# Will this change to a Trainium2 kernel pass its check?

The kernel runs 3 model parts in a row (gte, moonl, ernie) on the 8 cores of one Trainium2 chip. It is written with Tile and Bass and kept as a source tree under src/, which a build step joins into one file. The check builds it, runs it in the instruction-level simulator with the race detector on, and compares the outputs with a reference. The source before the change passes.

## The change

~~~diff
--- a/src/schedule.py
+++ b/src/schedule.py
@@ -36,13 +36,13 @@
     m_queries = m_loads.queries(k)
     items = g_loads.own(k) + m_queries[:6]
     items += [gate(s.s_mix, 2 * SENT)] + m_queries[6:] + m_loads.latent(k)
-    items += [gate(s.s_x1, 3 * SENT)] + out_w + gate_up[:4]
-    items += [gate(s.s_part, 3 * SENT), gate(s.gt, 4)] + gate_up[4:7] + keys[:3]
-    items += [gate(s.s_lat, 4 * SENT), gate(s.up, 4)] + gate_up[7:] + keys[3:]
-    items += [gate(s.mz, 1)] + down_w + e_loads.key_value_w(k) + [gate(s.vp, 4)] + values[:3]
+    items += [gate(s.s_x1, 3 * SENT)] + out_w + gate_up[:3]
+    items += [gate(s.s_part, 3 * SENT), gate(s.gt, 4)] + gate_up[3:6] + keys[:3]
+    items += [gate(s.s_lat, 4 * SENT), gate(s.up, 4)] + gate_up[6:] + keys[3:]
+    items += [gate(s.mz, 1)] + down_w + e_loads.key_value_w(k) + [gate(s.vp, 4)] + values[:2]
     quiet = [gate(s.s_mmix, SENT), gate(s.fh, 1)] + e_keys.gates(gate, s, 8) + queries[:2]
     quiet += e_keys.gates(gate, s, len(e_keys.GROUPS)) + queries[2:]
-    calm = [gate(s.s_h2, 3 * SENT), gate(s.s_f2, 4 * SENT)] + values[3:] + e_loads.out_w(k)
+    calm = [gate(s.s_h2, 3 * SENT), gate(s.s_f2, 4 * SENT)] + values[2:] + e_loads.out_w(k)
     return items, quiet, calm, e_loads.gate_w(k) + e_loads.up_w(k) + e_loads.down_w(k)
 def sp(k):
     nc, s = k.nc, k.s
~~~

## Review

The change moves two gate_up items and one values item behind later gates in src/schedule.py. The question for this read is how the lists gate_up, keys, values and queries are built, and which queue issues them.

~~~text
$ cat -n src/schedule.py | sed -n '1,80p'
1	from types import SimpleNamespace
2	from src.common import arena, attention, consts, params, sems, stream
3	from src.common import exchange, fill, warm
4	from src.common.exchange import FIRST_GOT, SENT
5	from src.ernie import attn as e_attn
6	from src.ernie import keys as e_keys
7	from src.ernie import loads as e_loads
8	from src.ernie import mlp as e_mlp
9	from src.ernie import oproj as e_oproj
10	from src.ernie import plan as e_plan
11	from src.ernie import qkv as e_qkv
12	from src.gte import attn as g_attn
13	from src.gte import loads as g_loads
14	from src.gte import mlp as g_mlp
15	from src.gte import oproj as g_oproj
16	from src.gte import plan as g_plan
17	from src.gte import qkv as g_qkv
18	from src.gte import rows as g_rows
19	from src.gte import side as g_side
20	from src.gte import turn as g_turn
21	from src.moonl import ahead as m_ahead
22	from src.moonl import attn as m_attn
23	from src.moonl import first as m_first
24	from src.moonl import inp as m_inp
25	from src.moonl import lift as m_lift
26	from src.moonl import loads as m_loads
27	from src.moonl import mlp as m_mlp
28	from src.moonl import oproj as m_oproj
29	from src.moonl import plan as m_plan
30	from src.moonl import proj as m_proj
31	from src.moonl import reorder as m_reorder
32	from src.moonl import rows as m_rows
33	def loads(k):
34	    s, gate = k.s, stream.gate
35	    out_w, gate_up, down_w, keys, queries, values = m_loads.out_w(k), m_loads.gate_up_w(k), m_loads.down_w(k), e_loads.keys(k), e_loads.queries(k), e_loads.values(k)
36	    m_queries = m_loads.queries(k)
37	    items = g_loads.own(k) + m_queries[:6]
38	    items += [gate(s.s_mix, 2 * SENT)] + m_queries[6:] + m_loads.latent(k)
39	    items += [gate(s.s_x1, 3 * SENT)] + out_w + gate_up[:4]
40	    items += [gate(s.s_part, 3 * SENT), gate(s.gt, 4)] + gate_up[4:7] + keys[:3]
41	    items += [gate(s.s_lat, 4 * SENT), gate(s.up, 4)] + gate_up[7:] + keys[3:]
42	    items += [gate(s.mz, 1)] + down_w + e_loads.key_value_w(k) + [gate(s.vp, 4)] + values[:3]
43	    quiet = [gate(s.s_mmix, SENT), gate(s.fh, 1)] + e_keys.gates(gate, s, 8) + queries[:2]
44	    quiet += e_keys.gates(gate, s, len(e_keys.GROUPS)) + queries[2:]
45	    calm = [gate(s.s_h2, 3 * SENT), gate(s.s_f2, 4 * SENT)] + values[3:] + e_loads.out_w(k)
46	    return items, quiet, calm, e_loads.gate_w(k) + e_loads.up_w(k) + e_loads.down_w(k)
47	def sp(k):
48	    nc, s = k.nc, k.s
49	    first = g_loads.inputs(k) + g_loads.out_w(k) + g_loads.gate_w(k) + g_loads.up_w(k) + g_loads.down_w(k)
50	    sizes = []
51	    stream.issue(k, first, sizes, bound=None)
52	    k.pid = nc.sync.partition_id()
53	    parts = loads(k)
54	    k.at = stream.places(first + [x for part in parts for x in part])
55	    for part, bound in zip(parts, (stream.FULL, stream.QUIET, stream.CALM, stream.SLOW)):
56	        stream.issue(k, part, sizes, bound)
57	    nc.sync.wait_ge(s.rw, 3)
58	    nc.sync.wait_ge(s.l0, 2 * FIRST_GOT)
59	    nc.sync.nop().then_inc(s.done0, 1)
60	def pool(k):
61	    nc, s = k.nc, k.s
62	    consts.pool(k)
63	    g_qkv.pool_fill(k)
64	    g_turn.pool(k)
65	    g_qkv.pool(k, k.g.wkh, k.g.wk, "wk")
66	    g_qkv.pool(k, k.g.wqh, k.g.wq, "wq")
67	    exchange.hello(k)
68	    consts.pool_loads(k)
69	    attention.pool(k, k.ga)
70	    g_attn.pool(k)
71	    g_oproj.pool(k)
72	    m_reorder.pool(k)
73	    m_first.pool_clear(k)
74	    g_mlp.pool(k)
75	    m_inp.pool(k)
76	    m_proj.pool(k)
77	    m_lift.pool(k)
78	    g_rows.pool(k)
79	    g_side.pool_parts(k)
80	    attention.pool(k, k.ma)
~~~

The first read showed that src/schedule.py hands each part of the loads to stream.issue with its own bound. The question for this read is how issue, places and gate in src/common/stream.py count bytes, waits and semaphores.

~~~text
$ cat -n src/common/stream.py | sed -n '1,80p'
1	from math import prod
2	from src.common.sems import RING
3	FULL, CALM, QUIET, SLOW = 3000 * 1024, 1600 * 1024, 1100 * 1024, 800 * 1024
4	def load(name, dst, src):
5	    return (name, dst, src)
6	def gate(sem, count):
7	    return (None, sem, count)
8	def places(items):
9	    at = {}
10	    for i, (name, _, _) in enumerate(x for x in items if x[0]):
11	        at.setdefault(name, []).append(i)
12	    return at
13	def issue(k, items, sizes, bound):
14	    sp, ring, waited = k.nc.sync, k.s.ring, -1
15	    for name, a, b in items:
16	        if name is None:
17	            sp.wait_ge(a, b)
18	            continue
19	        i, size, j = len(sizes), 2 * prod(a.shape), len(sizes)
20	        room = (bound or 2**40) - size
21	        while j > 0 and room >= sizes[j - 1]:
22	            j -= 1
23	            room -= sizes[j]
24	        for before in sorted({max(j - 1, waited), i - RING}):
25	            if before >= 0 and (before > waited or before == i - RING):
26	                sp.wait_ge(ring[before % RING], 16 * (before // RING + 1))
27	        waited = max(waited, j - 1)
28	        sp.dma_start(a, b).then_inc(ring[i % RING], 16)
29	        sizes.append(size)
30	def landed(k, engine, name):
31	    for i in k.at[name][-RING:]:
32	        engine.wait_ge(k.s.ring[i % RING], 16 * (i // RING + 1))
33	def pieces(name, dst, src, tiles):
34	    n = dst.shape[1]
35	    return [load(name, dst[:, t : min(t + tiles, n)], src[:, t : min(t + tiles, n)]) for t in range(0, n, tiles)]
36	def by_row(k, name):
37	    return k.ins[name][:, :].rearrange("(t p) n -> p t n", p=128)
~~~

In src/common/stream.py line 29 grows the sizes list per load, lines 24 to 27 wait on earlier loads, and lines 31 and 32 make a reader wait for the last RING loads of one name. The question for this read is which tiles and names the gate_up, out_w and down_w loads use.

~~~text
$ cat -n src/moonl/loads.py | sed -n '1,50p'
1	from concourse import bass
2	from src.common.stream import by_row, load, pieces
3	def queries(k):
4	    return pieces("mwq", k.m.wq9[:, 1:9].rearrange("p t j n -> p t (j n)"), by_row(k, "moonl_w_q"), 1)
5	def latent(k):
6	    m, ins = k.m, k.ins
7	    out = pieces("mwkv", m.wkv[:], by_row(k, "moonl_w_kv"), 8)
8	    lift = ins["moonl_w_lift"][:, :].rearrange("(t p) (r h x) -> r p t h x", p=128, h=2, r=8)[bass.ds(k.pid, 1)]
9	    out += [load("mlift", m.lift[:, t], lift[:, :, t].squeeze(0)) for t in range(2)]
10	    for j, name in enumerate(("cos", "sin")):
11	        out.append(load("mtab", m.tab[:, j, :], ins[f"moonl_{name}"][:, :].rearrange("(i r) d -> r i d", r=8)[bass.ds(k.pid, 1)].squeeze(0)))
12	    return out
13	def out_w(k):
14	    return pieces("mwo", k.m.mwo[:], by_row(k, "moonl_w_o"), 2)
15	def gate_up_w(k):
16	    return pieces("mwg", k.m.mwg[:], by_row(k, "moonl_w_gate"), 2) + pieces("mwu", k.m.mwu[:], by_row(k, "moonl_w_up"), 2)
17	def down_w(k):
18	    m, src = k.m, k.ins["moonl_w_down"]
19	    return pieces("mwd", m.mwd[:, 0:5], src[0:640, :].rearrange("(t p) n -> p t n", p=128), 2) + [load("mwd", m.mwd[64:128, 5], src[640:704, :])]
~~~

The gate_up list is pieces of two tiles each from k.m.mwg, then pieces from k.m.mwu. The question for this read is which tiles the ernie lists keys, queries and values fill, in how many pieces.

~~~text
$ cat -n src/ernie/loads.py | sed -n '1,50p'
1	from concourse import bass
2	from src.common.stream import by_row, load, pieces
3	def cache(k, name, dst, source):
4	    half = k.pid % 2
5	    src = k.ins[source][:, :, :, :].rearrange("(i c x) h (p t) d -> c x h i p t d", c=4, x=2, p=128)[bass.ds(k.pid // 2, 1)].squeeze(0)
6	    return [load(name, dst[:, 3 * j + i], src[bass.ds(core, 1), bass.ds(half, 1), i].squeeze(0).squeeze(0))
7	            for j, core in enumerate((half, 1 - half)) for i in range(3)]
8	def keys(k):
9	    out = cache(k, "kc", k.e.kc, "ernie_k_past")
10	    return out[:3] + [("kc2", dst, src) for _, dst, src in out[3:]]
11	def values(k):
12	    return cache(k, "vc", k.e.vc, "ernie_v_past")
13	def key_value_w(k):
14	    return pieces("ewk", k.e.ewk[:], by_row(k, "ernie_w_k"), 8) + pieces("ewv", k.e.ewv[:], by_row(k, "ernie_w_v"), 8)
15	def down_w(k):
16	    return pieces("ewd", k.e.ewd[:], by_row(k, "ernie_w_down"), 3)
17	def queries(k):
18	    return pieces("ewq", k.e.ewq[:], by_row(k, "ernie_w_q"), 2)
19	def out_w(k):
20	    return pieces("ewo", k.e.ewo[:], by_row(k, "ernie_w_o"), 2)
21	def gate_w(k):
22	    return pieces("ewg", k.e.ewg[:], by_row(k, "ernie_w_gate"), 4)
23	def up_w(k):
24	    return pieces("ewu", k.e.ewu[:], by_row(k, "ernie_w_up"), 4)
~~~

The keys list has three kc and three kc2 items and the values list six vc items, each filling one slice of k.e.kc or k.e.vc. The question for this look is who reads mwg, mwu, who waits for or sets s.gt, s.up, s_part and s_lat, and how RING is set.

~~~text
$ grep -rnE 'mwg|mwu|\bs\.gt\b|\bs\.up\b|s_part\b|s_lat\b|\bs\.mz\b|\bs\.vp\b|RING =|RING,' src
src/gte/side.py:21:    first_half(k, k.g.wg, 2, k.s.gt)
src/gte/side.py:23:    first_half(k, k.g.wu, 3, k.s.up)
src/gte/side.py:25:    k.nc.scalar.wait_ge(k.s.gt, len(CFG.GROUPS) + 1)
src/gte/side.py:29:    dve.wait_ge(s.up, len(CFG.GROUPS) + 1)
src/gte/mlp.py:62:        exchange.to_die(k, [(x, g.psum[:, x - 1], g.part[:, x - 1], arrived)], s.s_part)
src/gte/qkv.py:42:        last.then_inc(s.vp, 1)
src/gte/qkv.py:53:        act.wait_ge(s.vp, i + 1)
src/ernie/mlp.py:52:    k.nc.gpsimd.wait_ge(k.s.mz, 2)
src/moonl/proj.py:69:    for sem, sends in ((s.s_mix, 2), (s.s_x1, 3), (s.s_part, 3)):
src/moonl/proj.py:72:    exchange.to_all(k, m.krA[64:96], m.krT[64:96, :], s.xk, s.s_lat, "repeat", "R p f -> S p R f")
src/moonl/proj.py:74:    exchange.to_all(k, m.latA[:].rearrange("p r t n -> p r (t n)"), m.latT[:].rearrange("p t n -> p (t n)"), s.xl, s.s_lat, "repeat", "R p f -> S p R f")
src/moonl/proj.py:76:    exchange.to_all(k, m.qA[0:64], m.qn[:], s.xn, s.s_lat, "rearrange", "R (h d) S n -> S d R (h n)", h=2)
src/moonl/proj.py:78:    exchange.to_all(k, m.qA[64:96], m.qr[:].rearrange("p x h n -> p x (h n)"), s.xr, s.s_lat, "rearrange", "R (S d) x c -> S (x d) R c", d=16)
src/moonl/first.py:50:    k.nc.gpsimd.memset(k.m.mwd[:, 5], 0.0).then_inc(k.s.mz, 1)
src/moonl/first.py:51:    k.nc.gpsimd.memset(k.m.land1[:].bitcast(F32), 0.0).then_inc(k.s.mz, 1)
src/moonl/first.py:60:    for name in ("mwg", "mwu", "mwd"):
src/moonl/first.py:66:    half(k, m.mwg, 4)
src/moonl/first.py:68:    half(k, k.m.mwu, 5)
src/moonl/mlp.py:11:        yield from mlp.up_steps(k, CFG, m.h2[:], m.mwg, m.mwu, g, G0, 0, 1)
src/moonl/mlp.py:14:        yield from mlp.up_steps(k, CFG, m.h2[:], m.mwg, m.mwu, g, G0, 1)
src/moonl/mlp.py:15:    yield from mlp.up_steps(k, CFG, m.h2[:], m.mwg, m.mwu, 2, G0)
src/moonl/attn.py:49:    k.nc.gpsimd.wait_ge(k.s.s_lat, 4 * SENT)
src/moonl/plan.py:6:MLP = {**stack(W1, W2, ("mwd", (P, 6, 1024), BF)), **stack(W2, W3, ("mwg", (P, 8, 704), BF), ("mwu", (P, 8, 704), BF))}
src/moonl/lift.py:22:    last.then_inc(s.vp, 1)
src/moonl/lift.py:40:    dve.wait_ge(s.vp, 4)
src/moonl/loads.py:16:    return pieces("mwg", k.m.mwg[:], by_row(k, "moonl_w_gate"), 2) + pieces("mwu", k.m.mwu[:], by_row(k, "moonl_w_up"), 2)
src/schedule.py:40:    items += [gate(s.s_part, 3 * SENT), gate(s.gt, 4)] + gate_up[4:7] + keys[:3]
src/schedule.py:41:    items += [gate(s.s_lat, 4 * SENT), gate(s.up, 4)] + gate_up[7:] + keys[3:]
src/schedule.py:42:    items += [gate(s.mz, 1)] + down_w + e_loads.key_value_w(k) + [gate(s.vp, 4)] + values[:3]
src/common/mlp.py:14:    for w, ps, sem in ((wg, g % 2, s.gt), (wu, 2 + g % 2, s.up)):
src/common/mlp.py:26:    act.wait_ge(s.gt, g0 + g + 1)
src/common/mlp.py:33:    dve.wait_ge(s.up, g0 + g + 1)
src/common/sems.py:2:RING = 12
src/common/sems.py:14:    "s_mix", "s_x1", "s_part", "s_lat", "s_mmix", "s_h2", "s_mpart", "s_f2",
~~~

The look showed RING = 12 in src/common/sems.py line 2, eight gate_up pieces, four mwg and four mwu, which are read in src/moonl/first.py line 60 onward and src/moonl/mlp.py, and several gate setters. The question for this read is what the tensor engine does in src/moonl/first.py around the wait for mwg, mwu and mwd.

~~~text
$ cat -n src/moonl/first.py | sed -n '1,80p'
1	from src.common import exchange, warm
2	from src.common.consts import col
3	from src.common.exchange import GOT
4	from src.common.isa import ALU, BF, F32, cast, spread
5	from src.common.norms import TABLES, rms_act, rms_pe
6	from src.common.stream import landed
7	from src.ernie import keys
8	from src.gte import side
9	from src.moonl.config import CFG, FIRST, HIDDEN
10	from src.moonl import mlp
11	from src.moonl.inp import x
12	SLOT = (1, 0, 2, 3)
13	OWN = SLOT.index(0)
14	N = 8 * FIRST
15	COLS = len(SLOT) * FIRST
16	def normed(k):
17	    return k.m.hF[:, :, 0 : N // 2].bitcast(BF).rearrange("p b (t n) -> p b t n", t=8)
18	def residual(k):
19	    return k.m.hF[:, :, N // 2 : N // 2 + N]
20	def down(k):
21	    return k.bank.f32(6, 8 * COLS).rearrange("p (m b n) -> p b m n", m=8, b=len(SLOT))
22	def columns(ap):
23	    return ap.rearrange("p (t n) -> p t n", t=8)
24	def own(k):
25	    return columns(residual(k)[:, OWN])
26	def dve_residual(k, out):
27	    dve = k.nc.vector
28	    dve.wait_ge(k.s.fw, 5)
29	    for a, b in ((0, 6), (6, 8)):
30	        dve.tensor_tensor(own(k)[:, a:b], out[:, a:b, 0:FIRST], x(k, a, b - 1)[:, :, 0:FIRST], op=ALU.add).then_inc(k.s.fx, 1)
31	def act_norm(k):
32	    act, m, s = k.nc.scalar, k.m, k.s
33	    act.wait_ge(s.fx, 2)
34	    rms_act(k, 2, 1, own(k), columns(m.fsq[:]), m.frs[:], k.bank.f32(3, FIRST, at=480), 8, k.c.eps[:, 1:2])
35	def pe_squares(k):
36	    rms_pe(k, 2, 1, columns(k.m.fsq[:]), k.bank.f32(3, FIRST, at=480), range(8))
37	def dve_norm(k):
38	    dve, m, s = k.nc.vector, k.m, k.s
39	    dve.wait_ge(s.fx, 2)
40	    dve.tensor_tensor(columns(m.fxg[:]), own(k), cast(col(k, "moonl_g_m"), FIRST), op=ALU.mult).then_inc(s.ng, 1)
41	    dve.wait_ge(s.ng, 4)
42	    dve.wait_ge(s.nr, 4)
43	    dve.tensor_tensor(normed(k)[:, OWN], columns(m.fxg[:]), spread(m.frs[:], 1, 8), op=ALU.mult).then_inc(s.fh, 1)
44	def pool_send(k):
45	    m, s = k.m, k.s
46	    k.nc.gpsimd.wait_ge(s.fh, 1)
47	    exchange.to_die(k, [(x, m.hF[:, SLOT.index(x)], m.hF[:, OWN], s.xf1) for x in range(1, 4)], s.sent)
48	def pool_clear(k):
49	    k.nc.gpsimd.wait_ge(k.s.op, 1)
50	    k.nc.gpsimd.memset(k.m.mwd[:, 5], 0.0).then_inc(k.s.mz, 1)
51	    k.nc.gpsimd.memset(k.m.land1[:].bitcast(F32), 0.0).then_inc(k.s.mz, 1)
52	def half(k, w, b):
53	    out = k.bank.f32(b, len(HIDDEN) * COLS).rearrange("p (f b n) -> p f b n", f=len(HIDDEN), b=len(SLOT))
54	    for f, first in enumerate(HIDDEN):
55	        for t in range(8):
56	            last = k.nc.tensor.matmul(out[:, f], w[:, t, first : first + 128], normed(k)[:, :, t, :], start=t == 0, stop=t == 7)
57	    last.then_inc(k.s.fg, 1)
58	def pe_gate(k):
59	    pe, m, s = k.nc.tensor, k.m, k.s
60	    for name in ("mwg", "mwu", "mwd"):
61	        landed(k, pe, name)
62	    pe.wait_ge(s.kev_a, len(keys.ON_ACT))
63	    pe.wait_ge(s.kev_d, len(keys.ON_DVE))
64	    pe.wait_ge(s.fh, 1)
65	    pe.wait_ge(s.xf1, 3 * GOT)
66	    half(k, m.mwg, 4)
67	def pe_up(k):
68	    half(k, k.m.mwu, 5)
69	def pe(k):
70	    pe, m, s = k.nc.tensor, k.m, k.s
71	    pe.wait_ge(s.fa, 2)
72	    out = k.bank.f32(6, 8 * COLS).rearrange("p (m c) -> p m c", m=8)
73	    for f in range(len(HIDDEN)):
74	        for i in range(8):
75	            last = pe.matmul(out[:, i], m.mwd[:, f, i * 128 : i * 128 + 128], m.fhid[:, f, :], start=f == 0 and i == 0, stop=f == len(HIDDEN) - 1 and i == 7)
76	    last.then_inc(s.fd, 1)
77	    side.pe_mean(k)
78	    side.pe_squares(k)
79	    k.fill.to(mlp.OWN)
80	    warm.keep(k, 4, 5)
~~~

In src/moonl/first.py line 60 the tensor engine waits for all pieces of mwg, mwu and mwd before line 66, so pieces 3 and 6 are not read earlier there. The question for this read is the engine order in the schedule around the steps of src/moonl/mlp.py.

~~~text
$ cat -n src/schedule.py | sed -n '80,150p'
80	    attention.pool(k, k.ma)
81	    e_mlp.clear(k)
82	    g_side.pool_sum(k)
83	    m_attn.pool(k)
84	    m_oproj.pool(k)
85	    g_side.pool_rows(k)
86	    e_oproj.pool_pair(k)
87	    m_mlp.pool(k, (0,))
88	    e_oproj.pool_all(k)
89	    m_mlp.pool(k, (1, 2))
90	    m_rows.pool(k)
91	    e_mlp.pool(k)
92	    m_rows.pool_done(k)
93	    for sem, sends in ((s.s_mpart, 3), (s.s_f2, 4), (s.sent, 18)):
94	        nc.gpsimd.wait_ge(sem, sends * SENT)
95	def pe(k):
96	    k.pid_pe = k.nc.tensor.partition_id()
97	    k.nc.tensor.wait_ge(k.s.ones, 1)
98	    warm.keep(k, 6, 7)
99	    g_turn.pe(k, (0, 1, 2))
100	    g_turn.pe_biases(k)
101	    g_turn.pe_tables(k)
102	    g_qkv.pe(k, 0)
103	    g_turn.pe(k, (3, 4))
104	    g_qkv.pe(k, 1)
105	    g_qkv.pe(k, 2)
106	    g_qkv.pe_values(k)
107	    g_attn.pe(k, k.ga)
108	    g_turn.pe_own(k)
109	    params.pe(k)
110	    g_oproj.pe(k)
111	    g_mlp.pe(k)
112	    m_inp.pe(k)
113	    m_proj.pe(k)
114	    g_rows.pe(k)
115	    g_side.pe_down(k)
116	    e_keys.pe(k, e_keys.EARLY)
117	    m_lift.pe(k)
118	    m_attn.pe(k, k.ma)
119	    m_oproj.pe(k)
120	    k.fill.give(m_mlp.steps(k))
121	    m_first.pe(k)
122	    e_qkv.pe(k)
123	    e_attn.pe(k)
124	    e_oproj.pe(k)
125	    e_mlp.pe(k)
126	    m_rows.pe(k)
127	    e_mlp.pe_down(k)
128	    e_mlp.finish_pe(k)
129	def act(k):
130	    consts.act_loads(k)
131	    k.nc.scalar.preload_act_table_set("natural_log_exp_and_others")
132	    g_turn.act(k)
133	    g_qkv.act(k)
134	    attention.act(k, k.ga)
135	    g_turn.act_own(k)
136	    g_oproj.act(k)
137	    g_mlp.act(k)
138	    m_inp.act(k)
139	    m_proj.act(k)
140	    g_side.act_parts(k)
141	    e_keys.act(k, e_keys.EARLY)
142	    m_lift.act(k)
143	    m_ahead.act_exp(k)
144	    attention.act(k, k.ma)
145	    m_oproj.act(k)
146	    g_side.act_squares(k)
147	    g_side.act_rstd(k)
148	    e_qkv.act(k)
149	    m_mlp.act_up(k, (0,))
150	    e_attn.act(k)
~~~

src/schedule.py shows the orders of pool, tensor and scalar engines. The question for this read is what stands ahead of the vc wait in src/ernie/attn.py.

~~~text
$ cat -n src/ernie/attn.py | sed -n '1,70p'
1	from src.common.isa import ACT, ALU, AX, spread
2	from src.common.stream import landed
3	from src.moonl import mlp
4	from src.ernie.config import COLS, LESS, MAXIMA, MIXED, NEW_LESS, NK, SCALE, SCORES, SEQ, SPLIT, SUMS
5	PARTS = ((6, 0, SPLIT), (7, SPLIT, NK - SPLIT))
6	def bank(k, part):
7	    b, _, n = PARTS[part]
8	    return k.bank.f32(b, COLS * n).rearrange("p (t c) -> p t c", c=COLS)
9	def pe(k):
10	    pe, e, s = k.nc.tensor, k.e, k.s
11	    pe.wait_ge(s.er, 3)
12	    new = k.bank.f32(5, COLS)
13	    for j in range(SEQ):
14	        q = e.eq6[:, 0:8, j]
15	        pe.matmul(new[:, 8 * j : 8 * j + 8], e.eq6[:, 8, j : j + 1].to_broadcast([128, 128]), q, start=j == 0, stop=j == SEQ - 1)
16	    for part, (_, first, n) in enumerate(PARTS):
17	        for t in range(n):
18	            k.fill(2)
19	            for j in range(SEQ):
20	                last = pe.matmul(bank(k, part)[:, t, 8 * j : 8 * j + 8], e.kT[:, 11 * j + first + t, :], e.eq6[:, 0:8, j], start=t == 0 and j == 0, stop=t == n - 1 and j == SEQ - 1)
21	        last.then_inc(s.ep, 1)
22	    k.fill(6)
23	    pe.wait_ge(s.em, 4)
24	    pe.transpose(k.bank.f32(4, 128, rows=(0, COLS)), e.m1[:], k.c.id_f[:]).then_inc(s.ep, 1)
25	    k.fill(4)
26	    pe.wait_ge(s.em, 6)
27	    for part, (_, _, n) in enumerate(PARTS):
28	        pe.matmul(bank(k, part), k.c.ones[:COLS, :], spread(e.dg[:], 1, n), start=False, stop=True, skip_group_check=True).then_inc(s.ep, 1)
29	    pe.matmul(new, k.c.ones[:COLS, :], e.dg[:], start=False, stop=True, skip_group_check=True).then_inc(s.ep, 1)
30	    k.fill(5)
31	    pe.wait_ge(s.ew, 2)
32	    for t in range(NK):
33	        last = pe.matmul(k.bank.f32(4, COLS), k.c.ones[:], e.pT[:, t, :], start=t == 0, stop=t == NK - 1)
34	    last.then_inc(s.ep, 1)
35	    landed(k, pe, "vc")
36	    for j in range(SEQ):
37	        k.fill(1)
38	        for t in range(NK):
39	            last = pe.matmul(k.bank.f32(6, COLS)[:, 8 * j : 8 * j + 8], e.vc[:, j, t, :], e.pT[:, t, 8 * j : 8 * j + 8], start=t == 0, stop=t == NK - 1)
40	    last.then_inc(s.ep, 1)
41	    k.fill.to(mlp.UP)
42	def act(k):
43	    act, e, s = k.nc.scalar, k.e, k.s
44	    for part, (_, first, n) in enumerate(PARTS):
45	        act.wait_ge(s.ep, LESS[part])
46	        act.activation(e.pT[:, first : first + n, :], bank(k, part), ACT.Exp, scale=SCALE).then_inc(s.ew, 1)
47	    act.wait_ge(s.ep, NEW_LESS)
48	    act.activation(e.pn[:], k.bank.f32(5, COLS), ACT.Exp, scale=SCALE).then_inc(s.ew, 1)
49	def dve(k):
50	    dve, e, s = k.nc.vector, k.e, k.s
51	    for part, dst in enumerate((e.m1, e.m2)):
52	        dve.wait_ge(s.ep, SCORES[part])
53	        dve.tensor_reduce(dst[:], bank(k, part).rearrange("p t c -> p c t"), axis=AX.X, op=ALU.max).then_inc(s.em, 1)
54	    dve.wait_ge(s.em, 1)
55	    dve.tensor_tensor(e.m1[:], e.m1[:], k.bank.f32(5, COLS), op=ALU.max).then_inc(s.em, 1)
56	    dve.wait_ge(s.em, 3)
57	    dve.tensor_tensor(e.m1[:], e.m1[:], e.m2[:], op=ALU.max).then_inc(s.em, 1)
58	    dve.wait_ge(s.ep, MAXIMA)
59	    dve.tensor_reduce(e.m3[:], k.bank.f32(4, 128, rows=(0, COLS)), axis=AX.X, op=ALU.max).then_inc(s.em, 1)
60	    dve.wait_ge(s.em, 5)
61	    dve.tensor_scalar(e.dg[:], k.c.id[:COLS, :COLS], e.m3[:], -1.0, op0=ALU.mult, op1=ALU.mult).then_inc(s.em, 1)
62	def dve_mix(k):
63	    dve, e, s = k.nc.vector, k.e, k.s
64	    groups = lambda ap: ap.rearrange("p (j g) -> p j g", g=8)
65	    dve.wait_ge(s.ew, 3)
66	    dve.tensor_tensor(groups(e.pvn[:]), groups(e.pn[:]), spread(e.qk[:, 9, :], 2, 8), op=ALU.mult).then_inc(s.en, 1)
67	    dve.wait_ge(s.ep, SUMS)
68	    dve.tensor_tensor(e.tot[:], k.bank.f32(4, COLS), e.pn[:], op=ALU.add).then_inc(s.en, 1)
69	    dve.wait_ge(s.en, 2)
70	    dve.reciprocal(e.tot[:], e.tot[:]).then_inc(s.en, 1)
~~~

Line 35 of src/ernie/attn.py waits for all vc pieces, behind score waits. The question for this look is who sends on s_h2 and s_f2, who sets fh and s_mmix, and who names ring.

~~~text
$ grep -rnE 's_h2|s_f2|s_mmix|s\.fh\b|s\.lx\b|s\.lz\b|"ring|\bring\b' src
src/ernie/keys.py:25:            pe.wait_ge(s.lx, 1)
src/ernie/keys.py:26:            pe.wait_ge(s.lz, 1)
src/moonl/proj.py:49:    act.copy(m.krT[64:96, :], k.bank.bf(5, 64, rows=(64, 96))).then_inc(s.lx, 1)
src/moonl/proj.py:61:    dve.tensor_tensor(m.latT[:], pl, cast(col(k, "moonl_g_c"), 64), op=ALU.mult).then_inc(s.lz, 1)
src/moonl/proj.py:71:    pool.wait_ge(s.lx, 1)
src/moonl/proj.py:73:    pool.wait_ge(s.lz, 1)
src/moonl/first.py:43:    dve.tensor_tensor(normed(k)[:, OWN], columns(m.fxg[:]), spread(m.frs[:], 1, 8), op=ALU.mult).then_inc(s.fh, 1)
src/moonl/first.py:46:    k.nc.gpsimd.wait_ge(s.fh, 1)
src/moonl/first.py:64:    pe.wait_ge(s.fh, 1)
src/moonl/first.py:113:                        (3, m.frecv[:, 2, 0], m.fpart[:, three], s.xp3_3), (3, m.frecv[:, 2, 1], m.fpart[:, two], s.xp3_3)], s.s_f2)
src/moonl/attn.py:51:    exchange.to_all(k, m.mixR[:], m.mix[:], k.s.xm, k.s.s_mmix, "rearrange", "R (S i) b n -> S (b i) R n", i=16)
src/moonl/oproj.py:61:    exchange.to_die(k, [(x, k.m.h2[:, x], k.m.h2[:, 0], k.s.xx2) for x in range(1, 4)], k.s.s_h2)
src/schedule.py:43:    quiet = [gate(s.s_mmix, SENT), gate(s.fh, 1)] + e_keys.gates(gate, s, 8) + queries[:2]
src/schedule.py:45:    calm = [gate(s.s_h2, 3 * SENT), gate(s.s_f2, 4 * SENT)] + values[3:] + e_loads.out_w(k)
src/schedule.py:93:    for sem, sends in ((s.s_mpart, 3), (s.s_f2, 4), (s.sent, 18)):
src/common/stream.py:14:    sp, ring, waited = k.nc.sync, k.s.ring, -1
src/common/stream.py:26:                sp.wait_ge(ring[before % RING], 16 * (before // RING + 1))
src/common/stream.py:28:        sp.dma_start(a, b).then_inc(ring[i % RING], 16)
src/common/stream.py:32:        engine.wait_ge(k.s.ring[i % RING], 16 * (i // RING + 1))
src/common/sems.py:14:    "s_mix", "s_x1", "s_part", "s_lat", "s_mmix", "s_h2", "s_mpart", "s_f2",
src/common/sems.py:19:    s.ring = [tc.alloc_semaphore(f"ring{i}") for i in range(RING)]
~~~

s_h2 is sent in src/moonl/oproj.py line 61 and s_f2 in src/moonl/first.py line 113; RING gives twelve ring semaphores incremented in src/common/stream.py line 28. The question for this read is what must finish before the s_f2 send.

~~~text
$ cat -n src/moonl/first.py | sed -n '80,130p'
80	    warm.keep(k, 4, 5)
81	    side.pe_rows(k)
82	def act(k):
83	    act, m, s = k.nc.scalar, k.m, k.s
84	    act.preload_act_table(CFG.FUNC)
85	    act.wait_ge(s.fg, 1)
86	    act.activation(m.fact[:], k.bank.f32(4, len(HIDDEN) * COLS), CFG.FUNC).then_inc(s.fa, 1)
87	    act.preload_act_table_set(TABLES)
88	def dve_hidden(k):
89	    dve, m, s = k.nc.vector, k.m, k.s
90	    dve.wait_ge(s.fg, 2)
91	    dve.wait_ge(s.fa, 1)
92	    dve.tensor_tensor(m.fhid[:].rearrange("p f c -> p (f c)"), m.fact[:], k.bank.f32(5, len(HIDDEN) * COLS), op=ALU.mult).then_inc(s.fa, 1)
93	def dve(k):
94	    dve, m, s = k.nc.vector, k.m, k.s
95	    dve.wait_ge(s.fd, 1)
96	    dve.tensor_copy(m.fpart[:].rearrange("p b (m n) -> p b m n", m=8), down(k)).then_inc(s.fp, 1)
97	    for j, x in enumerate((0, 1)):
98	        b = SLOT.index(x)
99	        dve.tensor_tensor(columns(m.fu[:, j]), columns(residual(k)[:, b]), down(k)[:, b], op=ALU.add).then_inc(s.fs, 1)
100	    flat = lambda ap: ap.rearrange("p j n -> p (j n)")
101	    side.dve_center(k)
102	    side.dve_out(k)
103	    for x in range(1, 4):
104	        dve.wait_ge(s.fs, x + 1)
105	        dve.wait_ge((s.xp3_1, s.xp3_2, s.xp3_3)[x - 1], 2 * GOT if x == 3 else GOT)
106	        out = k.e.x6[:].rearrange("p j t n -> p (j t n)") if x == 3 else flat(m.fu[:])
107	        dve.tensor_tensor(out, flat(m.fu[:]), flat(m.frecv[:, x - 1]), op=ALU.add).then_inc(s.y3 if x == 3 else s.fs, 1)
108	def pool(k):
109	    m, s = k.m, k.s
110	    k.nc.gpsimd.wait_ge(s.fp, 1)
111	    two, three = SLOT.index(2), SLOT.index(3)
112	    exchange.to_die(k, [(1, m.frecv[:, 0], m.fpart[:, 0:2], s.xp3_1), (2, m.frecv[:, 1], m.fpart[:, two : three + 1], s.xp3_2),
113	                        (3, m.frecv[:, 2, 0], m.fpart[:, three], s.xp3_3), (3, m.frecv[:, 2, 1], m.fpart[:, two], s.xp3_3)], s.s_f2)
~~~

The s_f2 send in src/moonl/first.py needs fp, set after the first-token down product. The question for this read is the exact order of waits in src/moonl/oproj.py on each engine.

~~~text
$ cat -n src/moonl/oproj.py | sed -n '8,65p'
8	from src.gte import side
9	from src.moonl import ahead, first
10	from src.moonl.inp import x
11	def out(k):
12	    return k.bank.f32(0, 512).rearrange("p (t n) -> p t n", t=8)
13	def pe(k):
14	    pe, m, s = k.nc.tensor, k.m, k.s
15	    landed(k, pe, "mwo")
16	    pe.wait_ge(s.dg, 16)
17	    pe.wait_ge(s.nm, 5)
18	    ahead.pe_out(k)
19	    keys.pe(k, keys.LATE[0:2])
20	    first.pe_squares(k)
21	    keys.pe(k, keys.LATE[2:])
22	    pe.wait_ge(s.xm, GOT)
23	    for r in range(8):
24	        last = pe.transpose(k.bank.bf(6, 512)[:, 64 * r : 64 * r + 64], m.mixR[:, r, :], k.c.id[:64, :64])
25	    last.then_inc(s.mtd, 1)
26	    first.pe_gate(k)
27	    pe.wait_ge(s.mtd, 4)
28	    for j in range(8):
29	        for r in range(8):
30	            last = pe.matmul(out(k)[:, j, :], m.mwo[:, r, j * 128 : j * 128 + 128], m.mixT[:, r, :], start=r == 0, stop=r == 7)
31	    last.then_inc(s.op, 1)
32	    first.pe_up(k)
33	    rms_pe(k, 2, 2, m.sq2[:], k.bank.f32(1, 64), range(8))
34	def act(k):
35	    m, s = k.m, k.s
36	    first.act_norm(k)
37	    keys.act(k, keys.LATE)
38	    k.nc.scalar.wait_ge(s.mtd, 3)
39	    k.nc.scalar.copy(m.mixT[:].rearrange("p r n -> p (r n)"), k.bank.bf(6, 512)).then_inc(s.mtd, 1)
40	    first.act(k)
41	    k.nc.scalar.wait_ge(s.rx, 2)
42	    rms_act(k, 2, 2, m.x2[:], m.sq2[:], m.rs2[:], k.bank.f32(1, 64), 8, k.c.eps[:, 1:2])
43	def dve(k):
44	    dve, m, s = k.nc.vector, k.m, k.s
45	    first.dve_residual(k, ahead.out(k))
46	    keys.dve(k, keys.LATE[0:2])
47	    first.dve_norm(k)
48	    keys.dve(k, keys.LATE[2:])
49	    side.dve_total(k)
50	    dve.wait_ge(s.op, 2)
51	    for a, b in ((0, 5), (6, 7)):
52	        dve.tensor_tensor(m.x2[:, a : b + 1], out(k)[:, a : b + 1], x(k, a, b), op=ALU.add).then_inc(s.rx, 1)
53	    dve.wait_ge(s.rx, 2)
54	    dve.tensor_tensor(m.xg2[:], m.x2[:], cast(col(k, "moonl_g_m"), 64), op=ALU.mult).then_inc(s.ng, 1)
55	    first.dve_hidden(k)
56	    rms_dve(k, 2, 2, m.xg2[:], m.rs2[:], m.h2[:, 0])
57	def pool(k):
58	    first.pool_send(k)
59	    first.pool(k)
60	    k.nc.gpsimd.wait_ge(k.s.no, H2)
61	    exchange.to_die(k, [(x, k.m.h2[:, x], k.m.h2[:, 0], k.s.xx2) for x in range(1, 4)], k.s.s_h2)
62	    side.pool_gain(k)
~~~

src/moonl/oproj.py calls pe_gate, pe_up, pool_send and pool before src/schedule.py reaches e_attn, so s_f2 likely precedes the vc wait. The question for this read is what in src/gte/mlp.py precedes the products of src/gte/side.py, which set gt and up to their fourth count.

~~~text
$ cat -n src/gte/mlp.py | sed -n '1,70p'
1	from src.common import exchange, fill, mlp, norms, warm
2	from src.common.consts import col
3	from src.common.exchange import GOT
4	from src.common.isa import ALU
5	from src.common.stream import landed
6	from src.gte import side
7	from src.gte.config import CFG, MAIN
8	from src.gte.oproj import sums
9	def tiles(ap):
10	    return ap.rearrange("p (t n) -> p t n", t=6)
11	def pe(k):
12	    pe, g, s = k.nc.tensor, k.g, k.s
13	    for name in ("gwg", "gwu", "gwd"):
14	        landed(k, pe, name)
15	    pe.wait_ge(s.no, norms.X1M)
16	    pe.wait_ge(s.nz, 1)
17	    pe.wait_ge(s.nr, 1)
18	    pe.wait_ge(s.xx1, 3 * GOT)
19	    for j in range(len(CFG.GROUPS)):
20	        fill.run(mlp.up_steps(k, CFG, g.x1M[:], g.wg, g.wu, j, 0))
21	    down = mlp.down_steps(k, CFG, g.hid, g.wd, 0)
22	    fill.some(down, 3 * 36)
23	    side.pe_gate(k)
24	    fill.run(down)
25	    warm.keep(k, 3, 1)
26	    mean, squares = sums(k, 0)
27	    norms.ln_pe_mean(k, [(s.zb, 2, tiles(g.vb[:])), (s.xp1_3, GOT, tiles(g.psum[:, 2]))], mean[:, 0:MAIN])
28	    side.pe_up(k)
29	    norms.ln_pe_squares(k, 1, 0, g.sq[:, :, 0:MAIN], squares[:, 0:MAIN])
30	    warm.keep(k, 6, 1)
31	def act(k):
32	    act, g, s = k.nc.scalar, k.g, k.s
33	    act.preload_act_table(CFG.FUNC)
34	    for j in range(len(CFG.GROUPS)):
35	        mlp.up_act(k, CFG, g.act, j, 0)
36	    for j in range(3):
37	        mlp.part_act(k, CFG, g.part, j, 0)
38	    side.act_gate(k)
39	    act.preload_act_table_set(norms.TABLES)
40	    act.wait_ge(s.su, 3)
41	    act.copy(g.vb[:], g.u[:]).then_inc(s.zb, 1)
42	    norms.ln_act_squares(k, 1, g.c[:, :, 0:MAIN], g.sq[:, :, 0:MAIN])
43	    norms.ln_act_rstd(k, 1, 0, 768, g.rs[:, 0:MAIN], sums(k, 0)[1][:, 0:MAIN], k.c.eps[:, 0:1])
44	def dve(k):
45	    dve, g, s = k.nc.vector, k.g, k.s
46	    for j in range(len(CFG.GROUPS)):
47	        mlp.up_dve(k, CFG, g.act, g.hid, j, 0)
48	    dve.wait_ge(s.no, norms.X1)
49	    mlp.sum_dve(k, CFG, g.x1[:].rearrange("p t n -> p (t n)"), g.psum, g.u[:], (s.xp1_1, s.xp1_2, s.xp1_3), 0)
50	    dve.wait_ge(s.su, 2)
51	    mlp.own_dve(k, CFG, g.u[:], g.u[:], 0)
52	    dve.wait_ge(s.su, 3)
53	    dve.wait_ge(s.xp1_3, GOT)
54	    z, c, xg = (t[:, :, 0:MAIN] for t in (g.z, g.c, g.xg))
55	    dve.tensor_tensor(z, tiles(g.u[:]), tiles(g.psum[:, 2]), op=ALU.add).then_inc(s.nz, 1)
56	    norms.ln_dve_center(k, 1, 0, z, c, sums(k, 0)[0][:, 0:MAIN])
57	    norms.ln_dve_out(k, 1, 0, c, xg, g.rs[:, 0:MAIN], col(k, "gte_b_m"), ((g.y0M[:], slice(0, MAIN)),))
58	def pool(k):
59	    g, s = k.g, k.s
60	    for x, arrived in ((1, s.xp1_1), (2, s.xp1_2), (3, s.xp1_3)):
61	        k.nc.gpsimd.wait_ge(s.pt, x)
62	        exchange.to_die(k, [(x, g.psum[:, x - 1], g.part[:, x - 1], arrived)], s.s_part)
63	    norms.ln_pool(k, 1, 0, g.c[:, :, 0:MAIN], g.xg[:, :, 0:MAIN], col(k, "gte_g_m"))
~~~

src/gte/mlp.py lines 19 to 28 put the main gate products, then side.pe_gate and side.pe_up, ahead of src/moonl/proj.py, whose lines 72 to 78 send s_lat; src/moonl/mlp.py reads mwg and mwu from filler given at src/schedule.py line 120, after pe_gate in program order. The question is whether the check accepts the changed kernel.

## Verdict

1. The change moves the fourth mwg piece behind s_part and gt, the third mwu piece behind s_lat and up, and the third vc piece behind the quiet gates, s_h2 and s_f2.
2. Overwrite: the three loads keep every gate they had and gain later ones, so old readers stay protected.
3. Early read: first.py lines 60 and 61 wait for every mwg, mwu and mwd piece; mlp filler follows on the tensor engine. attn.py line 35 waits for vc; RING is 12 and vc has six pieces, so stream.py line 31 covers all.
4. Index shift: stream.places counts the same concatenated lists that issue walks, so ring numbers agree. Line 26 waits for load i minus RING before its ring semaphore is reused, so different increments stay ordered.
5. Deadlock weighs most. gt and up reach four in gte/mlp.py, and proj.py sends s_lat, before pe_gate needs the moved pieces. first.py line 113 and oproj.py line 61 send s_f2 and s_h2, none behind vc; the remaining vc pieces already used those gates. The other waits ahead on sync are for loads or earlier stages. It likely passes.

Forecast: passes.

## The check

~~~text
tile_stack_gte_moonl_ernie.py: 47 modules, 2210 lines
Relative error of output 0 in the simulator: 3.686e-03
Relative error of output 1 in the simulator: 6.474e-03
Relative error of output 2 in the simulator: 8.240e-03
1 passed
~~~

## What the pass rests on

The changed kernel passed with three output errors between 3.686e-03 and 8.240e-03. The wait on vc in src/ernie/attn.py line 35 is the candidate for what the pass rests on. This look searches the documentation for the race detector and the read check.

~~~text
$ grep -rnE 'RaceCondition|race detector|potentially conflicting|uninitialized' docs
(library or docs, not printed)
~~~

The question is whether the changed kernel fails when the tensor engine no longer waits for vc at src/ernie/attn.py line 35.

The third vc piece is now issued after the gates on s_h2 and s_f2 and behind the query loads in queue order, as the last pieces are. The wait at src/ernie/attn.py line 35 on all six vc loads is what orders the last four of those DMA writes before the tensor engine reads e.vc in line 39. Without it no semaphore known from the lines read orders the last vc loads with those reads, so the race detector should report a RaceCondition.

~~~diff
--- a/src/ernie/attn.py
+++ b/src/ernie/attn.py
@@ -32,7 +32,6 @@
     for t in range(NK):
         last = pe.matmul(k.bank.f32(4, COLS), k.c.ones[:], e.pT[:, t, :], start=t == 0, stop=t == NK - 1)
     last.then_inc(s.ep, 1)
-    landed(k, pe, "vc")
     for j in range(SEQ):
         k.fill(1)
         for t in range(NK):
~~~

The build should succeed and the run should fail with a RaceCondition between a vc load on the sync queue and the tensor engine's reads of e.vc; a conflicting-bytes error is less likely.

~~~text
tile_stack_gte_moonl_ernie.py: 47 modules, 2209 lines
E   concourse.bass_interp.WorkerRaceCondition: Worker process crashed during simulation: 1 (exit code 1), 2 (exit code 1), 3 (exit code 1), 4 (exit code 1), 6 (exit code 1), 8 (exit code 1)
E   Worker 1 raised bass_rust.RaceCondition: Single-core race (core 0)
E   READ(timed_kernel/vc_251) without proper synchronization with prior op WRITE(timed_kernel/vc_251) that updates ring7 to 96, but this READ only waited on ring7 >= 80. The prior op is SDMA packets on HWDGE queue of SP (qSPDynamicHW) engines 0,1,2,3,4,5,6,7,8,9,10,11,12,13,14,15 (#67 on engine 0).
E   Prior Instruction I-464 :  SP DMACopy wait:S[ring4]>=96 out=[dt.bfloat16@timed_kernel/vc_251_set+2816:[[8448, 128], [1, 1408]], R64[SP_bcreg0_lo:SP_bcreg0_hi]] in=[dt.bfloat16@ernie_v_past_set:R[SP_tmp_11065][[1408, 128], [1, 1408]], R64[SP_bcreg0_lo:SP_bcreg0_hi]] queue=qSPDynamicHW mode=Copy oob_is_err=True cce_op=AluOpType.bypass single_packet=False ant_dge_precooked=True  update:S[ring7]+=16 layer=timed_kernel
E   Current Instruction I-9699 :  PE Matmult out=[dt.float32@banks_set+3088:[[4096, 128], [1, 8]]] in=[dt.bfloat16@timed_kernel/pT_269_set+16:[[528, 128], [1, 8]], dt.bfloat16@timed_kernel/vc_251_set+2816:[[8448, 128], [1, 128]]] start_tensor_calc=True stop_tensor_calc=False tile_size=(128, 128) tile_position=(0, 0)  layer=timed_kernel
E   Prior WRITE AP: PhysicalAccessPattern(ap=[[8448, 128], [1, 1408]], offset=2816, dtype=dt.bfloat16, dynamic_ap_info=None, memref='timed_kernel/vc_251', memsetref='timed_kernel/vc_251_set', shape_register=None, bass_ap=None)
E   Current READ AP: PhysicalAccessPattern(ap=[[8448, 128], [1, 128]], offset=2816, dtype=dt.bfloat16, dynamic_ap_info=None, memref='timed_kernel/vc_251', memsetref='timed_kernel/vc_251_set', shape_register=None, bass_ap=None)
E   Shadow view of prior WRITE:1843
E   Shadow view of current READ:1145
E   Prior Instruction Traceback:
E     File "test_sim_stack_gte_moonl_ernie.py", line 1161, in test_tile_stack_gte_moonl_ernie
E       _rtest()
E     File "test_sim_stack_gte_moonl_ernie.py", line 867, in test_tile_stack_gte_moonl_ernie
E       _ret = tile_stack_gte_moonl_ernie_kernel(tc, ins, outs)
E     File "src/main.py:6, in tile_stack_gte_moonl_ernie_kernel
E       schedule__run(tc, ins, outs)
E     File "src/schedule.py:204, in schedule__run
E       program(k)
E     File "src/schedule.py:56, in schedule__sp
E       common_stream__issue(k, part, sizes, bound)
E     File "src/common/stream.py:28, in common_stream__issue
E       sp.dma_start(a, b).then_inc(ring[i % common_sems__RING], 16)
E   Current Instruction Traceback:
E     File "test_sim_stack_gte_moonl_ernie.py", line 1161, in test_tile_stack_gte_moonl_ernie
E       _rtest()
E     File "test_sim_stack_gte_moonl_ernie.py", line 867, in test_tile_stack_gte_moonl_ernie
E       _ret = tile_stack_gte_moonl_ernie_kernel(tc, ins, outs)
E     File "src/main.py:6, in tile_stack_gte_moonl_ernie_kernel
E       schedule__run(tc, ins, outs)
E     File "src/schedule.py:204, in schedule__run
E       program(k)
E     File "src/schedule.py:123, in schedule__pe
E       ernie_attn__pe(k)
E     File "src/ernie/attn.py:38, in ernie_attn__pe
E       last = pe.matmul(k.bank.f32(6, ernie_config__COLS)[:, 8 * j : 8 * j + 8], e.vc[:, j, t, :], e.pT[:, t, 8 * j : 8 * j + 8], start=t == 0, stop=t == ernie_config__NK - 1)
E   caused by RuntimeError: in instruction I-9699: OpDebugInfo(OpDebugInfoData { op_name: None, tensorizer_id: None, filename: Some("tile_stack_gte_moonl_ernie.py"), lineno: Some(548), bass_funcname: Some("ernie_attn__pe"), kernel_name: Some("test_tile_stack_gte_moonl_ernie:timed_kernel"), 
E   (The other workers' errors are in this exception's `raised`, and on stderr.)
1 failed
~~~

## Why

In src/schedule.py the change puts one mwg, one mwu and one vc load behind later gates on the sync queue; each keeps the gates it had. In src/common/stream.py, issue and landed both take a load's ring semaphore and count from its place in the list, so landed still names the vc loads in their new order. The changed kernel passed. With the landed wait at src/ernie/attn.py line 35 removed from it, the run raised RaceCondition on vc at offset 2816, the third slice: its load raises ring7 to 96, the read had waited for 80. The runs do not isolate the mwg and mwu waits, the gates or the absence of a deadlock.

The kernel held with three or two vc loads ahead of the later gates and the landed wait kept, and the changed kernel failed without that wait.

Read before the verdict: src/schedule.py:1-80, src/common/stream.py:1-80, src/moonl/loads.py:1-50, src/ernie/loads.py:1-50, src/moonl/first.py:1-80, src/schedule.py:80-150, src/ernie/attn.py:1-70, src/moonl/first.py:80-130, src/moonl/oproj.py:8-65, src/gte/mlp.py:1-70.
